# Will this change to a Trainium2 kernel pass its check?

The kernel runs 3 model parts in a row (w2v, aftf, olmo1) on the 8 cores of one Trainium2 chip. It is written with Tile and Bass and kept as a source tree under src/, which a build step joins into one file. The check builds it, runs it in the instruction-level simulator with the race detector on, and compares the outputs with a reference. The source before the change passes.

## The change

~~~diff
--- a/src/aftf/enter.py
+++ b/src/aftf/enter.py
@@ -8,8 +8,12 @@
     with section(K, "enter_aftf") as s:
         ready = norms.mean_var(s, nc, sc)
         s.dve.wait(norms.rstd(s, nc, sc, EPS, a["power"][0:64, 0:1], ready))
-        s.pool.wait(s.dve.tick(norms.normalize(nc, a["zg2"][:, :], x[:, :], sc)))
-        s.pool.tick(nc.gpsimd.tensor_tensor(out=a["xC"][:, :], in0=x[:, :], in1=a["bo2"][:, :], op=ALU.add))
+        s.dve.tick(norms.normalize(nc, a["zg2"][:, :], x[:, :], sc))
         s.last(s.dve, x, a["zg2"], a["stg2"])
-        s.last(s.pool, x, a["xC"], a["bo2"], a["power"])
+        s.last(s.pool, a["power"])
+def residual(K, x):
+    a = K.A
+    with section(K, "residual_aftf") as s:
+        s.pool.tick(K.nc.gpsimd.tensor_tensor(out=a["xC"][:, :], in0=x[:, :], in1=a["bo2"][:, :], op=ALU.add))
+        s.last(s.pool, x, a["xC"], a["bo2"])
 
--- a/src/aftf/mix.py
+++ b/src/aftf/mix.py
@@ -41,6 +41,7 @@
         both = s.dve.tick(nc.vector.scalar_tensor_tensor(out=hvT[:, :], in0=v, scalar=vec[:, BV : BV + 1], in1=heT[:, :], op0=ALU.add, op1=ALU.mult))
         he = flip(K, s, a.half(3)[:, 0:512], heT, heN, heavy, s.dve, nc.vector.tensor_copy)
         hv = flip(K, s, a.half(0)[:, 0:512], hvT, hvN, both, s.act, nc.scalar.copy)
+        nc.scalar.activation(out=a["warm"][:, :], in_=a["power"][:, :], func=ACTF.Sigmoid)
         s.dve.wait(weigh(K, s, 4, heN, he))
         part = s.dve.tick(nc.vector.reciprocal(rden[:, :], a.bank(4)))
         q, full = project(K, s, 2, "wq2")
@@ -56,5 +57,5 @@
         s.dve.tick(step)
         s.last(s.pe, a["x1_d"], a["wk2"], a["wv2"], a["wq2"], a["bkrow"], a["ones"], a["ident"], a["nearT"])
         s.last(s.dve, heT, hvT, sig, heN, hvN, rden, a["mix2_s"], vec, m, *a.pair[0:3])
-        s.last(s.act, heT, hvN, sig, vec, m, a.pair[0], a.pair[1])
+        s.last(s.act, heT, hvN, sig, vec, m, a["warm"], a["power"], a.pair[0], a.pair[1])
 
--- a/src/common/mlp.py
+++ b/src/common/mlp.py
@@ -31,11 +31,13 @@
 def down(K, s, p, banks, tiles, dve=True):
     nc, a, T = K.nc, K.A, p.T
     w, hid = a[p.wdn], a[p.hid]
-    s.pe.wait(*banks.emptied[-1:])
+    ready = banks.emptied[-1:]
+    s.pe.wait(*banks.emptied[-2 * len(chunks(T)) : -len(chunks(T))])
     for j in tiles:
         for r0, nr in chunks(T):
             ps = banks.take(nr * T)
             for k in range(4):
+                s.pe.wait(*ready if k == 3 else ())
                 mm = nc.tensor.matmul(ps, lhsT=w[:, k, 128 * j : 128 * j + 128], rhs=hid[:, k, r0 * T : r0 * T + nr * T], start=k == 0, stop=k == 3)
             e, copy = (s.dve, nc.vector.tensor_copy) if dve and banks.i % 2 == 0 else (s.act, nc.scalar.copy)
             e.wait(s.pe.tick(mm))
--- a/src/schedule.py
+++ b/src/schedule.py
@@ -38,25 +38,24 @@
         rest = qkv.Rest(K, load.project(K) + load.kept(K) + load.up(K) + load.down(K) + load.after(K) + olmo1_load.vectors(K))
         attend.steps(K, both, 12, rest, head=lambda s: w2v_enter.tiles(K, s))
         scatter(K, "mixA_d", "mixA_s")
-        attend.steps(K, both, 4, rest, loads={0: olmo1_load.gate_up(K, "up00", "up01", "gate00"), 3: olmo1_load.gate_up(K, "gate01")})
+        attend.steps(K, both, 3, rest, kept=attend.FLIPS, loads={0: olmo1_load.gate_up(K, "up00", "up01", "gate00"), 2: olmo1_load.gate_up(K, "gate01")})
         project.matmuls(K, A)
         project.statistics(K, A)
         aftf_load.columns(K)
         project.norm(K, A)
         project.columns(K, A)
         gather(K, "hA_d", "hA_s")
-        attend.steps(K, both, 6)
+        attend.steps(K, both, 5, rest)
         project.bias(K, A)
         tables.load(K, ACTF.Gelu_apprx_tanh)
         olmo1_load.cast(K)
         fold = olmo1_fold.Fold(K, 0)
         olmo1_fold.steps(K, fold)
-        mlp.run(K, A, range(4), loads=aftf_load.positions(K) + aftf_load.early(K) + aftf_load.after(K) + aftf_load.up(K) + aftf_load.down(K))
-        mlp.run(K, A, downs=range(4), dve=False)
+        mlp.run(K, A, range(4), range(4), dve=False, loads=aftf_load.positions(K) + aftf_load.early(K) + aftf_load.after(K) + aftf_load.up(K))
         scatter(K, "pA_d0", "pA_s0")
         mlp.run(K, A, downs=range(4, 8), dve=False)
         pA = scatter(K, "pA_d1", "pA_s1", later=True)
-        attend.steps(K, both, 4)
+        attend.steps(K, both, 6)
         near.weigh(K)
         pA()
         scatter(K, "mixB_d", "mixB_s")
@@ -66,6 +65,7 @@
         enter.run(K, a["yA"])
         project.columns(K, aftf_groups.ENTER)
         x1 = gather(K, "x1_d", "x1_s", later=True)
+        enter.residual(K, a["yA"])
         project.matmuls(K, B)
         project.statistics(K, B)
         project.norm(K, B)
@@ -75,8 +75,9 @@
         project.bias(K, B)
         mix.run(K, aftf_load.late(K)[1:])
         scatter(K, "mix2_d", "mix2_s")
+        tables.load(K, ACTF.Gelu_apprx_tanh)
         mlp.run(K, B, (0, 1))
-        project.matmuls(K, P, olmo1_load.gate_up(K, "up11", "up10"))
+        project.matmuls(K, P, aftf_load.down(K) + olmo1_load.gate_up(K, "up11"))
         project.statistics(K, P)
         project.norm(K, P)
         mlp.run(K, B, (2,))
@@ -84,12 +85,10 @@
             project.columns(K, p)
             gather(K, p.hd, p.h)
         project.bias(K, P)
-        fold = olmo1_fold.Fold(K, 1)
-        olmo1_fold.steps(K, fold, 8)
         mlp.run(K, B, (3,), (0, 1), dve=False)
     with exchange.round_of(K, 7, "p2_0_d0", "p2_0_d1", "z3_d", "pB_d0", "pB_d1", "y0_root", "y1_root0"):
         stores.send_stripes(K, a["y0_root"], w2v.A.stripes, a["yA"])
-        mlp.run(K, C, range(4), range(4), loads=olmo1_load.gate_up(K, "gate10"))
+        mlp.run(K, C, range(4), range(4), loads=olmo1_load.gate_up(K, "gate10", "up10"))
         scatter(K, "p2_0_d0", "p2_0_s0")
         mlp.run(K, C, downs=range(4, 8))
         scatter(K, "p2_0_d1", "p2_0_s1")
@@ -102,7 +101,7 @@
         mlp.run(K, B, downs=(7,))
         mlp.run(K, D, range(4))
         tables.load(K, ACTF.Silu)
-        olmo1_fold.steps(K, fold)
+        olmo1_fold.steps(K, olmo1_fold.Fold(K, 1))
         z3()
         scatter(K, "pB_d0", "pB_s0")
         scatter(K, "pB_d1", "pB_s1")
--- a/src/w2v/qkv.py
+++ b/src/w2v/qkv.py
@@ -39,7 +39,7 @@
     return cols.rearrange("p (i two) -> p i two", two=2)[:, :, odd]
 class Rest:
     CHUNKS = {2: (2, 1), 3: (2, 1), 4: (2, 1), 5: (2, 1), 8: (1, 1), 9: (1, 0), 12: (0, 1), 13: (0, 1), 14: (0, 1)}
-    WARM = {0: 3, 1: 7, 6: 2, 7: 2, 12: 2, 13: 2, 14: 2, 15: 2}
+    WARM = {0: 3, 1: 7, 6: 2, 7: 2}
     NEEDS = (5, 10, 11, 15)
     def __init__(self, K, loads):
         self.K, self.h0, self.h1, self.marks, self.loads = K, K.A["h0_0"], K.A["h0_1"], [], loads
~~~

## Review

The diff alters the order and arguments of steps in src/schedule.py, among them attend.steps, mlp.run, tables.load and the folds. What stands around the changed hunks, in which rounds, and in what order do loads come?

~~~text
$ cat -n src/schedule.py | sed -n '20,99p'
20	    nc = tc.nc
21	    with nc.sbuf_tensor("arena", [128, arena.SIZE // 4], arena.F32) as slab:
22	        K = Kernel(tc, ins, outs, arena.Arena(nc, slab, PLAN))
23	        with tc.manual_schedule():
24	            stages(K)
25	def stages(K):
26	    a, load_ = K.A, K.stream.issue
27	    A, B, (C, D), P = GROUP["A"], GROUP["B"], aftf_groups.STRIPES, aftf_groups.PROJECT
28	    load_(K, "first", load.first(K))
29	    load.entered(K)
30	    consts.make(K)
31	    qkv.zeros(K)
32	    load_(K, "late_rows", load.late_rows(K) + aftf_load.rows(K))
33	    K.read_rank()
34	    with exchange.round_of(K, 6, "h0_1", "mixA_d", "mixB_d", "hA_d", "pA_d0", "pA_d1"):
35	        w2v_enter.rows_first(K)
36	        gather(K, "h0_1", "h0_s")
37	        both = attend.Attend(K, (w2v.A, w2v.B))
38	        rest = qkv.Rest(K, load.project(K) + load.kept(K) + load.up(K) + load.down(K) + load.after(K) + olmo1_load.vectors(K))
39	        attend.steps(K, both, 12, rest, head=lambda s: w2v_enter.tiles(K, s))
40	        scatter(K, "mixA_d", "mixA_s")
41	        attend.steps(K, both, 4, rest, loads={0: olmo1_load.gate_up(K, "up00", "up01", "gate00"), 3: olmo1_load.gate_up(K, "gate01")})
42	        project.matmuls(K, A)
43	        project.statistics(K, A)
44	        aftf_load.columns(K)
45	        project.norm(K, A)
46	        project.columns(K, A)
47	        gather(K, "hA_d", "hA_s")
48	        attend.steps(K, both, 6)
49	        project.bias(K, A)
50	        tables.load(K, ACTF.Gelu_apprx_tanh)
51	        olmo1_load.cast(K)
52	        fold = olmo1_fold.Fold(K, 0)
53	        olmo1_fold.steps(K, fold)
54	        mlp.run(K, A, range(4), loads=aftf_load.positions(K) + aftf_load.early(K) + aftf_load.after(K) + aftf_load.up(K) + aftf_load.down(K))
55	        mlp.run(K, A, downs=range(4), dve=False)
56	        scatter(K, "pA_d0", "pA_s0")
57	        mlp.run(K, A, downs=range(4, 8), dve=False)
58	        pA = scatter(K, "pA_d1", "pA_s1", later=True)
59	        attend.steps(K, both, 4)
60	        near.weigh(K)
61	        pA()
62	        scatter(K, "mixB_d", "mixB_s")
63	    with exchange.round_of(K, 5, "x1_d", "hB_d", "mix2_d", "h2_d0", "h2_d1"):
64	        finish.run(K, A, ("stg2", 0), aftf_load.late(K)[:1])
65	        near.flip(K)
66	        enter.run(K, a["yA"])
67	        project.columns(K, aftf_groups.ENTER)
68	        x1 = gather(K, "x1_d", "x1_s", later=True)
69	        project.matmuls(K, B)
70	        project.statistics(K, B)
71	        project.norm(K, B)
72	        project.columns(K, B)
73	        x1()
74	        gather(K, "hB_d", "hB_s")
75	        project.bias(K, B)
76	        mix.run(K, aftf_load.late(K)[1:])
77	        scatter(K, "mix2_d", "mix2_s")
78	        mlp.run(K, B, (0, 1))
79	        project.matmuls(K, P, olmo1_load.gate_up(K, "up11", "up10"))
80	        project.statistics(K, P)
81	        project.norm(K, P)
82	        mlp.run(K, B, (2,))
83	        for p in (C, D):
84	            project.columns(K, p)
85	            gather(K, p.hd, p.h)
86	        project.bias(K, P)
87	        fold = olmo1_fold.Fold(K, 1)
88	        olmo1_fold.steps(K, fold, 8)
89	        mlp.run(K, B, (3,), (0, 1), dve=False)
90	    with exchange.round_of(K, 7, "p2_0_d0", "p2_0_d1", "z3_d", "pB_d0", "pB_d1", "y0_root", "y1_root0"):
91	        stores.send_stripes(K, a["y0_root"], w2v.A.stripes, a["yA"])
92	        mlp.run(K, C, range(4), range(4), loads=olmo1_load.gate_up(K, "gate10"))
93	        scatter(K, "p2_0_d0", "p2_0_s0")
94	        mlp.run(K, C, downs=range(4, 8))
95	        scatter(K, "p2_0_d1", "p2_0_s1")
96	        mlp.run(K, B, downs=(2, 3, 4))
97	        finish.run(K, C, ("stg2", 2), olmo1_load.gate_up(K, "gate11"))
98	        olmo1_enter.run(K, a["y2"])
99	        mlp.run(K, B, downs=(5, 6))
~~~

src/schedule.py lines 39, 41, 48 and 59 give 12+4+6+4 attend steps before the change, against 12+3+5+6 after it. Where in src/ are the names of the diff (FLIPS, warm, power, xC, bo2, up10) placed or used?

~~~text
$ grep -rnE 'FLIPS|kept=|"warm"|"power"|"xC"|"bo2"|up10|fold\.|def (down|load|positions|steps)\b|PLAN\b' src
src/olmo1/plan.py:3:AT = {"gate00": 0, "gate01": 8, "up00": 46, "up01": 54, "gate10": 16, "gate11": 86, "up10": 8, "up11": 54}
src/olmo1/plan.py:4:SPAN = {"gate00": (3, 15), "up00": (3, 15), "gate01": (3, 6), "up01": (3, 6), "gate10": (13, 16), "up10": (8, 16), "gate11": (13, 16), "up11": (8, 16)}
src/olmo1/plan.py:6:PLAN = {
src/olmo1/fold.py:29:def steps(K, fold, n=None):
src/olmo1/fold.py:30:    left = len(fold.todo) + 1 - fold.i
src/olmo1/fold.py:34:    with section(K, f"fold{fold.c}{fold.i}") as s:
src/olmo1/fold.py:35:        fold.into(s)
src/olmo1/fold.py:37:            fold.step()
src/olmo1/enter.py:9:        s.dve.wait(norms.rstd(s, nc, sc, EPS, a["power"][0:32, 0:1], ready))
src/olmo1/enter.py:12:        s.last(s.pool, a["power"])
src/olmo1/load.py:13:def down(K, *names):
src/schedule.py:18:PLAN = {**consts.PLAN, **w2v_plan.PLAN, **aftf_plan.PLAN, **olmo1_plan.PLAN}
src/schedule.py:22:        K = Kernel(tc, ins, outs, arena.Arena(nc, slab, PLAN))
src/schedule.py:52:        fold = olmo1_fold.Fold(K, 0)
src/schedule.py:53:        olmo1_fold.steps(K, fold)
src/schedule.py:79:        project.matmuls(K, P, olmo1_load.gate_up(K, "up11", "up10"))
src/schedule.py:87:        fold = olmo1_fold.Fold(K, 1)
src/schedule.py:88:        olmo1_fold.steps(K, fold, 8)
src/schedule.py:105:        olmo1_fold.steps(K, fold)
src/common/warm.py:8:    with section(K, "warm") as s:
src/common/tables.py:2:def load(K, func):
src/common/tables.py:4:        s.act.tick(K.nc.scalar.activation(out=K.A["warm"][:, :], in_=K.A["power"][:, :], func=func))
src/common/tables.py:5:        s.last(s.act, K.A["warm"], K.A["power"])
src/common/mlp.py:31:def down(K, s, p, banks, tiles, dve=True):
src/common/project.py:28:        norms.rstd(s, nc, sc, p.eps, a["power"][0:T, 0:1], norms.mean_var(s, nc, sc, ready))
src/common/project.py:30:        s.last(s.pool, a["power"], a[p.scratch])
src/common/consts.py:3:PLAN = {
src/common/consts.py:5:    "power": (203 * KB + 256, (128, 8), F32, 0, 17),
src/common/consts.py:6:    "warm": (203 * KB + 288, (128, 8), F32, 0, 17),
src/common/consts.py:11:    K.nc.gpsimd.memset(K.A["power"][:, :], -0.5)
src/common/consts.py:12:    K.nc.scalar.copy(K.A["warm"][:, :], K.A["power"][:, :])
src/aftf/groups.py:4:PROJECT = SimpleNamespace(T=MINE, mix="mix2_d", w="wo2", bias_row=None, halves=(0, 2), xb="xC", x="xC", z="zg2", scratch="stg2", row=1, eps=EPS, after="bd2")
src/aftf/groups.py:8:        wdn="wdn2", ps=f"p2_{h}_s", pd=f"p2_{h}_d", x="xC", y="y2",
src/aftf/plan.py:3:PLAN = {
src/aftf/plan.py:22:    "xC": (110 * KB, (64, 1024), F32, 8, 15),
src/aftf/plan.py:30:    "bo2": (199 * KB, (64, 1024), BF16, 5, 8),
src/aftf/enter.py:10:        s.dve.wait(norms.rstd(s, nc, sc, EPS, a["power"][0:64, 0:1], ready))
src/aftf/enter.py:12:        s.pool.tick(nc.gpsimd.tensor_tensor(out=a["xC"][:, :], in0=x[:, :], in1=a["bo2"][:, :], op=ALU.add))
src/aftf/enter.py:14:        s.last(s.pool, x, a["xC"], a["bo2"], a["power"])
src/aftf/load.py:19:    return [(K.A[n], K.A[n][:, :], K.ins["aftf_" + src][:].unsqueeze(0).broadcast_to([64, 1024])) for n, src in (("bo2", "b_o"), ("bd2", "b_mdown"))]
(55 lines in all)
~~~

The output stopped before all 55 lines, so no full list was shown. It put xC at 110 KB for phases 8 to 15, bo2 at 199 KB for phases 5 to 8, up10 at 8 KB and up11 at 54 KB. For attend and for hid: what lies where, until which phase, in src/w2v/plan.py?

~~~text
$ cat -n src/w2v/plan.py | sed -n '1,60p'
1	from src.common.types import BF16, F32
2	KB = 1024
3	PLAN = {
4	    **{f"xt{t}": ((46 + 2 * t) * KB, (128, 1024), BF16, 0, 0) for t in range(5)},
5	    "xe1": (56 * KB, (80, 1024), BF16, 0, 0),
6	    "sq": (147 * KB + 512, (128, 4, 1024), BF16, 0, 0),
7	    "h0_s": (58 * KB, (128, 8, 80), BF16, 0, 1),
8	    "h0_0": (0, (128, 8, 640), BF16, 0, 2),
9	    "h0_1": (10 * KB, (128, 8, 640), BF16, 0, 2),
10	    "wq1": (121 * KB, (128, 8, 128), BF16, 0, 2),
11	    "wk1": (123 * KB, (128, 8, 128), BF16, 0, 2),
12	    "wv1": (125 * KB, (128, 8, 128), BF16, 0, 2),
13	    "vT": (190 * KB, (128, 640), BF16, 1, 2),
14	    "qA": (135 * KB, (128, 512), BF16, 0, 6),
15	    "qB": (136 * KB, (128, 768), BF16, 0, 6),
16	    "kT0": (137 * KB + 512, (128, 1280), BF16, 0, 5),
17	    "kT1": (159 * KB, (128, 1280), BF16, 0, 5),
18	    "v": (140 * KB, (128, 10, 128), BF16, 0, 6),
19	    "p0": (142 * KB + 512, (128, 640), BF16, 2, 6),
20	    "p1": (142 * KB + 1792, (128, 640), BF16, 2, 6),
21	    "p2": (142 * KB + 3072, (128, 640), BF16, 2, 6),
22	    "p3": (142 * KB + 4352, (128, 640), BF16, 2, 6),
23	    **{f"pT{i}": ((181 * KB, 147 * KB + 512)[i // 2] + 4480 * (i % 2), (128, 5, 448), BF16, 2, 6) for i in range(4)},
24	    "wo1": (70 * KB, (128, 8, 1024), BF16, 0, 7),
25	    "wup1": (86 * KB, (128, 8, 512), BF16, 0, 9),
26	    "wdn1": (94 * KB, (128, 4, 1024), BF16, 0, 11),
27	    "xA": (102 * KB, (64, 1024), F32, 0, 8),
28	    "xB": (106 * KB, (96, 1024), F32, 0, 13),
29	    "xAb": (110 * KB, (64, 1024), BF16, 0, 5),
30	    "xBb": (195 * KB, (96, 1024), BF16, 0, 9),
31	    "mixA_s": (114 * KB, (128, 8, 64), BF16, 2, 4),
32	    "mixA_d": (115 * KB, (128, 8, 64), BF16, 0, 4),
33	    "mixB_s": (116 * KB, (128, 8, 96), BF16, 3, 7),
34	    "mixB_d": (117 * KB + 512, (128, 8, 96), BF16, 0, 7),
35	    "hA_s": (121 * KB, (128, 8, 64), BF16, 4, 6),
36	    "hB_s": (122 * KB, (128, 8, 96), BF16, 7, 9),
37	    "hA_d": (127 * KB, (128, 8, 512), BF16, 0, 6),
38	    "hB_d": (143 * KB, (128, 8, 768), BF16, 7, 9),
39	    "hidA": (159 * KB, (128, 4, 512), BF16, 6, 6),
40	    "hidB": (159 * KB, (128, 4, 768), BF16, 9, 11),
41	    **{f"pA_s{h}": (165 * KB + 4096 * h, (128, 8, 256), BF16, 6, 8) for h in range(2)},
42	    **{f"pA_d{h}": (173 * KB + 4096 * h, (128, 8, 256), BF16, 0, 8) for h in range(2)},
43	    **{f"pB_s{h}": (181 * KB + 6144 * h, (128, 8, 384), BF16, 11, 13) for h in range(2)},
44	    **{f"pB_d{h}": (143 * KB + 6144 * h, (128, 8, 384), BF16, 11, 13) for h in range(2)},
45	    "yA": (193 * KB, (64, 1024), BF16, 8, 10),
46	    "yB": (195 * KB, (96, 1024), BF16, 13, 14),
47	    "rows0": (22 * KB, (1, 2304), BF16, 0, 0),
48	    "rows1": (27 * KB, (1, 2688), BF16, 0, 1),
49	    "vec0": (198 * KB + 576, (128, 18), F32, 0, 2),
50	    "vec1": (197 * KB, (128, 40), F32, 0, 13),
51	    "bo1": (66 * KB, (1, 1024), BF16, 0, 7),
52	    "bd1": (68 * KB, (96, 1024), BF16, 0, 13),
53	    "st1": (62 * KB + 512, (128, 6, 16), F32, 0, 1),
54	    "stg1": (197 * KB + 768, (128, 2, 16), F32, 4, 13),
55	    "att1": (63 * KB, (128, 22, 4), F32, 2, 6),
56	    "zg": (64 * KB, (96, 1024), BF16, 4, 7),
57	}
~~~

Of src/aftf/plan.py only line 3, line 22 for xC and line 30 for bo2 are printed, so the neighbours of these tiles are unknown. Which other tiles share the bytes of xC, bo2 and the mlp weights, and in which phases?

~~~text
$ cat -n src/aftf/plan.py | sed -n '1,65p'
1	from src.common.types import BF16, F32
2	KB = 1024
3	PLAN = {
4	    "pos": (42 * KB, (128, 4, 512), BF16, 6, 9),
5	    "nearT": (156 * KB + 256, (128, 1280), BF16, 0, 10),
6	    "wq2": (22 * KB, (128, 8, 128), BF16, 6, 10),
7	    "wk2": (24 * KB, (128, 8, 128), BF16, 6, 10),
8	    "wv2": (20 * KB, (128, 8, 128), BF16, 6, 10),
9	    "wup2": (26 * KB, (128, 8, 512), BF16, 6, 14),
10	    "wdn2": (34 * KB, (128, 4, 1024), BF16, 6, 14),
11	    "wo2": (165 * KB, (128, 8, 1024), BF16, 9, 12),
12	    "x1_s": (123 * KB + 512, (128, 8, 64), BF16, 8, 10),
13	    "x1_d": (135 * KB, (128, 8, 512), BF16, 7, 10),
14	    "heT": (62 * KB, (128, 512), BF16, 10, 10),
15	    "hvT": (63 * KB, (128, 512), BF16, 10, 10),
16	    "sig": (64 * KB, (128, 512), BF16, 10, 10),
17	    "heN": (65 * KB, (128, 4, 128), BF16, 10, 10),
18	    "hvN": (66 * KB, (128, 4, 128), BF16, 10, 10),
19	    "rden": (114 * KB, (128, 512), F32, 10, 10),
20	    "mix2_s": (119 * KB, (128, 8, 64), BF16, 10, 12),
21	    "mix2_d": (120 * KB, (128, 8, 64), BF16, 10, 12),
22	    "xC": (110 * KB, (64, 1024), F32, 8, 15),
23	    "zg2": (205 * KB, (64, 1024), BF16, 8, 15),
24	    **{f"h2_s{h}": (124 * KB + 512 + 512 * h, (128, 8, 32), BF16, 12, 14) for h in range(2)},
25	    **{f"h2_d{h}": ((127 + 4 * h) * KB, (128, 8, 256), BF16, 10, 14) for h in range(2)},
26	    **{f"hid2_{h}": ((155 + 2 * h) * KB, (128, 4, 256), BF16, 14, 14) for h in range(2)},
27	    **{f"p2_{h}_s{j}": ((165 + 8 * h + 2 * j) * KB, (128, 8, 128), BF16, 14, 15) for h in range(2) for j in range(2)},
28	    **{f"p2_{h}_d{j}": ((169 + 8 * h + 2 * j) * KB, (128, 8, 128), BF16, 13, 15) for h in range(2) for j in range(2)},
29	    "y2": (42 * KB, (64, 1024), BF16, 15, 17),
30	    "bo2": (199 * KB, (64, 1024), BF16, 5, 8),
31	    "bd2": (201 * KB, (64, 1024), BF16, 5, 15),
32	    "vec2": (197 * KB + 160, (128, 40), F32, 0, 15),
33	    "rows2": (32 * KB + 256, (1, 4992), BF16, 0, 5),
34	    "stg2": (197 * KB + 512, (128, 3, 16), F32, 4, 15),
35	    "negmax": (198 * KB + 512, (128, 8), F32, 0, 10),
36	    "bkrow": (198 * KB + 128, (1, 128), BF16, 0, 10),
37	}
~~~

src/w2v/plan.py lines 17 and 39 put kT1 at 159 KB (phases 0 to 5) and hidA at 159 KB (phase 6), so an attend step moved behind mlp A could read lost keys. In aftf/plan.py, wdn2 at 34 KB overlaps rows2 at 32 KB. Which lines write or read kT and FLIPS?

~~~text
$ grep -rnE 'kT|FLIPS|kept|def |range\(26|blocks|hid[A2B]' src/w2v
src/w2v/config.py:12:    def tokens(self):
src/w2v/config.py:15:    def mine(self):
src/w2v/config.py:19:def rows(ap, first, step, start, n):
src/w2v/groups.py:4:def names(g, banks):
src/w2v/plan.py:16:    "kT0": (137 * KB + 512, (128, 1280), BF16, 0, 5),
src/w2v/plan.py:17:    "kT1": (159 * KB, (128, 1280), BF16, 0, 5),
src/w2v/plan.py:39:    "hidA": (159 * KB, (128, 4, 512), BF16, 6, 6),
src/w2v/plan.py:40:    "hidB": (159 * KB, (128, 4, 768), BF16, 9, 11),
src/w2v/enter.py:9:def rows_first(K):
src/w2v/enter.py:52:def tiles(K, s):
src/w2v/enter.py:77:def sums_of(K, s, t):
src/w2v/enter.py:81:def normalize(K, s, t, ready):
src/w2v/enter.py:85:def chunk(K, t, k, n=128):
src/w2v/enter.py:88:def flip(K, s, t, *ready):
src/w2v/enter.py:94:def emptied(K, s, g, full):
src/w2v/enter.py:97:def halves(s):
src/w2v/enter.py:99:def empty(K, s, clock, out, in_, k, full):
src/w2v/enter.py:106:def row_columns(K, s, ready):
src/w2v/enter.py:120:def keys_of(K, s, g, ready):
src/w2v/enter.py:124:def biased(K, s, g, full):
src/w2v/enter.py:127:def queries_of(K, s, g, *free):
src/w2v/enter.py:131:def asking(K, s, g, full):
src/w2v/enter.py:134:def values_of(K, s, t, bank, *free):
src/w2v/attend.py:5:def units(g, b):
src/w2v/attend.py:8:def pieces(g, b):
src/w2v/attend.py:14:FLIPS = (4, 6)
src/w2v/attend.py:17:    def __init__(self, K, groups):
src/w2v/attend.py:22:    def into(self, s):
src/w2v/attend.py:24:    def ends(self, i):
src/w2v/attend.py:29:    def at(self, i):
src/w2v/attend.py:31:    def step(self, rest=None):
src/w2v/attend.py:46:            self.flipped.append(flip(K, s, i - 3, FLIPS[(i - 3) % 2], self.scaled[i - 3], self.copied[-2:-1]))
src/w2v/attend.py:48:            self.flipped.append((self.flipped[-1][0], FLIPS[(i - 3) % 2]))
src/w2v/attend.py:58:def weigh(K, s, unit, i, pair_free, p_free):
src/w2v/attend.py:67:            rows, kT = slice(64 * e1, 64 * e1 + 64), a[f"kT{e1}"]
src/w2v/attend.py:69:            step = nc.tensor.matmul(out, lhsT=q[:, cols], rhs=kT[:, c : c + 320], start=True, stop=True)
src/w2v/attend.py:74:    s.last(s.pe, q, a["kT0"], a["kT1"])
src/w2v/attend.py:77:def scale(K, s, i, ready):
src/w2v/attend.py:84:def flip(K, s, i, bank, ready, bank_free):
src/w2v/attend.py:91:def copy(K, s, unit, i, ready, bank):
(69 lines in all)
~~~

The question here is how the mlp's up and down steps take banks, wait for hid and end their sections, in src/common/mlp.py.

~~~text
$ cat -n src/common/mlp.py | sed -n '1,75p'
1	from src.common.section import section
2	from src.common.types import ACTF
3	def chunks(T):
4	    n = 8 if 8 * T <= 512 else 4
5	    return [(r, n) for r in range(0, 8, n)]
6	class Banks:
7	    def __init__(self, K, s):
8	        self.K, self.s, self.i, self.emptied = K, s, 0, []
9	    def take(self, n):
10	        self.s.pe.wait(*self.emptied[-2:-1] if self.i > 1 else ())
11	        self.i += 1
12	        return self.K.A.bank(6 + (self.i - 1) % 2)[:, 0:n]
13	    def give(self, mark):
14	        self.emptied.append(mark)
15	        return mark
16	def up(K, s, p, banks, tiles):
17	    nc, a, T = K.nc, K.A, p.T
18	    h, w, hid = a[p.hd], a[p.wup], a[p.hid]
19	    for j in tiles:
20	        for r0, nr in chunks(T):
21	            ps = banks.take(nr * T)
22	            for k in range(8):
23	                cols = h[:, r0 : r0 + nr, T * k : T * k + T]
24	                mm = nc.tensor.matmul(ps, lhsT=w[:, k, 128 * j : 128 * j + 128], rhs=cols, start=k == 0, stop=k == 7)
25	            s.act.wait(s.pe.tick(mm))
26	            b, out = a[p.vec][:, p.bup + j : p.bup + j + 1], hid[:, j, r0 * T : r0 * T + nr * T]
27	            s.last(s.pe, h, w)
28	            s.last(s.act, hid, a[p.vec], a.pair[3])
29	            banks.give(s.act.tick(nc.scalar.activation(out=out, in_=ps, func=ACTF.Gelu_apprx_tanh, bias=b)))
30	            yield
31	def down(K, s, p, banks, tiles, dve=True):
32	    nc, a, T = K.nc, K.A, p.T
33	    w, hid = a[p.wdn], a[p.hid]
34	    s.pe.wait(*banks.emptied[-1:])
35	    for j in tiles:
36	        for r0, nr in chunks(T):
37	            ps = banks.take(nr * T)
38	            for k in range(4):
39	                mm = nc.tensor.matmul(ps, lhsT=w[:, k, 128 * j : 128 * j + 128], rhs=hid[:, k, r0 * T : r0 * T + nr * T], start=k == 0, stop=k == 3)
40	            e, copy = (s.dve, nc.vector.tensor_copy) if dve and banks.i % 2 == 0 else (s.act, nc.scalar.copy)
41	            e.wait(s.pe.tick(mm))
42	            out = a[f"{p.ps}{j // 4}"]
43	            s.last(s.pe, w, hid)
44	            s.last(e, out, a.pair[3])
45	            banks.give(e.tick(copy(out[:, r0 : r0 + nr, T * (j % 4) : T * (j % 4) + T], ps.rearrange("p (s t) -> p s t", t=T))))
46	            yield
47	def run(K, p, ups=(), downs=(), loads=(), dve=True):
48	    a = K.A
49	    with section(K, f"mlp_{p.hid}_{len(ups)}{len(downs)}") as s:
50	        banks = Banks(K, s)
51	        for steps in (up(K, s, p, banks, ups), down(K, s, p, banks, downs, dve)):
52	            for _ in steps:
53	                if banks.i == 1:
54	                    K.stream.put(K, s, loads, (s.pe, 1))
~~~

The grep named kT at src/w2v/attend.py line 67, read by pe; src/common/mlp.py lines 16 to 54 show the hid tiles and bank waits. For kT1 against hidA at 159 KB, and for kept=attend.FLIPS: which steps read kT, and which banks does FLIPS name?

~~~text
$ cat -n src/w2v/attend.py | sed -n '1,80p'
1	from src.common.section import section
2	from src.common.types import ACTF, ALU, AX
3	from src.w2v.config import BLOCK
4	from src.w2v.load import BV
5	def units(g, b):
6	    q0, n = g.spans[b]
7	    return [(g, b, e, q0 + 128 * i, 128 * i) for i in range(n // 128) for e in range(2)] + [(g, b, None, q0 + n - 64, n - 64)]
8	def pieces(g, b):
9	    q, end = g.spans[b][0], sum(g.spans[b])
10	    while q < end:
11	        stop = min(end, (q // 256 + 1) * 256)
12	        yield q - g.spans[b][0], q // 256, q % 256 // 32, (stop - q) // 32
13	        q = stop
14	FLIPS = (4, 6)
15	BREAK = 2
16	class Attend:
17	    def __init__(self, K, groups):
18	        self.K, self.s, self.i = K, None, 0
19	        first, second = ([u for b in range(2) for u in units(g, b)] for g in groups)
20	        self.todo = first + [None] * BREAK + second
21	        self.exps, self.scaled, self.flipped, self.copied, self.mixed = [], [], [], [], []
22	    def into(self, s):
23	        self.s = s
24	    def ends(self, i):
25	        if not 0 <= i < len(self.todo) or not self.todo[i]:
26	            return False
27	        after = self.todo[i + 1] if i + 1 < len(self.todo) else None
28	        return not after or after[:2] != self.todo[i][:2]
29	    def at(self, i):
30	        return self.todo[i] if 0 <= i < len(self.todo) else None
31	    def step(self, rest=None):
32	        K, s, i, n = self.K, self.s, self.i, len(self.todo)
33	        if self.at(i - 4):
34	            self.copied.append(copy(K, s, self.todo[i - 4], i - 4, *self.flipped[i - 4]))
35	        elif 0 <= i - 4 < n:
36	            self.copied.append(self.copied[-1])
37	        if rest:
38	            rest.go(s, i, 0)
39	        if self.at(i):
40	            self.exps.append(weigh(K, s, self.todo[i], i, self.exps[-2:-1], [m for m, _ in self.flipped[i - 4 : i - 3]]))
41	        elif i < n:
42	            self.exps.append(self.exps[-1])
43	        if rest:
44	            rest.go(s, i, 1)
45	        if self.at(i - 3):
46	            self.flipped.append(flip(K, s, i - 3, FLIPS[(i - 3) % 2], self.scaled[i - 3], self.copied[-2:-1]))
47	        elif 0 <= i - 3 < n:
48	            self.flipped.append((self.flipped[-1][0], FLIPS[(i - 3) % 2]))
49	        if rest:
50	            rest.go(s, i, 2)
51	        if self.at(i - 1):
52	            self.scaled.append(scale(K, s, i - 1, self.exps[i - 1]))
53	        elif 0 <= i - 1 < n:
54	            self.scaled.append(self.scaled[-1])
55	        if self.ends(i - 4):
56	            self.mixed.append(mix(K, s, *self.todo[i - 4][:2], self.copied[-2:], self.mixed[-1:]))
57	        self.i += 1
58	def weigh(K, s, unit, i, pair_free, p_free):
59	    nc, a = K.nc, K.A
60	    g, b, e, q0, _ = unit
61	    q, pair, p, att = a["q" + g.name], a.pair[i % 2], a[f"p{i % 4}"], a["att1"]
62	    st = att[:, i, :]
63	    s.pe.wait(*pair_free)
64	    for half in range(2):
65	        c = BLOCK * b + 320 * half
66	        for e1 in (0, 1) if e is None else (e,):
67	            rows, kT = slice(64 * e1, 64 * e1 + 64), a[f"kT{e1}"]
68	            out, cols = (pair[rows, half, 0:320], slice(q0, q0 + 64)) if e is None else (pair[:, half, 0:320], slice(q0, q0 + 128))
69	            step = nc.tensor.matmul(out, lhsT=q[:, cols], rhs=kT[:, c : c + 320], start=True, stop=True)
70	    s.dve.wait(s.pe.tick(step))
71	    top = s.dve.tick(nc.vector.tensor_reduce(out=st[:, 0:1], in_=pair[:, :, 0:320], axis=AX.XY, op=ALU.max, negate=True))
72	    s.act.wait(top, *p_free)
73	    out = p[:, :].rearrange("p (h c) -> p h c", h=2)
74	    s.last(s.pe, q, a["kT0"], a["kT1"])
75	    s.last(s.act, pair, att, p)
76	    return s.act.tick(nc.scalar.activation(out=out, in_=pair[:, :, 0:320], func=ACTF.Exp, bias=st[:, 0:1], scale=1.0, accum_out=st[:, 1:2]))
77	def scale(K, s, i, ready):
78	    nc, p, att = K.nc, K.A[f"p{i % 4}"], K.A["att1"]
79	    st = att[:, i, :]
80	    s.dve.wait(ready)
~~~

The WARM table of src/w2v/qkv.py loses its entries 12 to 15 while one more attend call gets rest: what do CHUNKS, WARM and NEEDS index, and what happens after the sixteenth step?

~~~text
$ cat -n src/w2v/qkv.py | sed -n '1,80p'
1	from src.common import warm
2	from src.common.types import ACTF, ALU
3	from src.w2v.config import BLOCK
4	from src.w2v.load import BK, BQ
5	def features(K, ps, w, cols):
6	    for k in range(8):
7	        step = K.nc.tensor.matmul(ps, lhsT=K.A[w][:, k, :], rhs=cols(k), start=k == 0, stop=k == 7)
8	    return step
9	def values(K, ps, cols):
10	    for k in range(8):
11	        step = K.nc.tensor.matmul(ps, lhsT=cols(k), rhs=K.A["wv1"][:, k, :], start=k == 0, stop=k == 7)
12	    return step
13	def zeros(K):
14	    for e in range(2):
15	        K.nc.gpsimd.memset(K.A[f"kT{e}"][64 - 64 * e : 128 - 64 * e, :], 0.0)
16	def keys(K, s, clock, c, n, ps, full):
17	    nc = K.nc
18	    clock.wait(full)
19	    for e in range(2):
20	        kT, rows = K.A[f"kT{e}"], slice(64 * e, 64 * e + 64)
21	        out, bias = kT[rows, c : c + n], K.A["vec0"][rows, BK : BK + 1]
22	        if clock is s.act:
23	            step = nc.scalar.activation(out=out, in_=ps[rows, :], func=ACTF.Identity, bias=bias)
24	        else:
25	            step = nc.vector.tensor_scalar(out=out, in0=ps[rows, :], scalar1=bias, scalar2=None, op0=ALU.add)
26	        s.last(clock, kT, K.A["vec0"])
27	    return clock.tick(step)
28	def queries(K, s, g, c, n, ps, full):
29	    q, b = K.A["q" + g], K.A["vec0"][:, BQ : BQ + 1]
30	    s.dve.wait(full)
31	    s.last(s.dve, q, K.A["vec0"])
32	    return s.dve.tick(K.nc.vector.tensor_scalar(out=q[:, c : c + n], in0=ps, scalar1=b, scalar2=0.125, op0=ALU.add, op1=ALU.mult))
33	def valued(K, s, clock, t, n, ps, full):
34	    clock.wait(full)
35	    s.last(clock, K.A["v"])
36	    copy = K.nc.scalar.copy if clock is s.act else K.nc.vector.tensor_copy
37	    return clock.tick(copy(K.A["v"][:, t : t + n, :], ps.rearrange("p (t f) -> p t f", f=128)))
38	def parity(cols, odd):
39	    return cols.rearrange("p (i two) -> p i two", two=2)[:, :, odd]
40	class Rest:
41	    CHUNKS = {2: (2, 1), 3: (2, 1), 4: (2, 1), 5: (2, 1), 8: (1, 1), 9: (1, 0), 12: (0, 1), 13: (0, 1), 14: (0, 1)}
42	    WARM = {0: 3, 1: 7, 6: 2, 7: 2, 12: 2, 13: 2, 14: 2, 15: 2}
43	    NEEDS = (5, 10, 11, 15)
44	    def __init__(self, K, loads):
45	        self.K, self.h0, self.h1, self.marks, self.loads = K, K.A["h0_0"], K.A["h0_1"], [], loads
46	        self.free = {5: [], 7: []}
47	        self.pieces = self.all()
48	    def go(self, s, i, place):
49	        K, self.s = self.K, s
50	        n = self.CHUNKS.get(i, (0, 0))[place] if place < 2 else 0
51	        for _ in range(n):
52	            next(self.pieces)
53	        if not place and i in self.NEEDS:
54	            s.pe.wait(*self.marks)
55	        if place == 2 and i in self.WARM:
56	            bank = 7 if 5 < i < 12 else 5
57	            s.pe.wait(*self.free[bank])
58	            warm.matmuls(K, K.A.bank(bank), self.WARM[i])
59	            s.last(s.pe, K.A["ident"], K.A.pair[bank // 2])
60	    def project(self, bank, cols, w, tokens, by, block=1):
61	        ps = self.K.A.bank(bank)[:, cols]
62	        self.s.pe.wait(*self.free[bank])
63	        for k in range(8):
64	            step = self.K.nc.tensor.matmul(ps, lhsT=self.K.A[w][:, k, :], rhs=tokens(k), start=k == 0, stop=k == 7)
65	            if k < 7 and k % by == by - 1:
66	                yield
67	        self.full = self.s.pe.tick(step)
68	        self.s.last(self.s.pe, self.K.A[w], self.K.A[f"h0_{block}"])
69	    def ready(self, bank, mark):
70	        self.free[bank] = [mark]
71	        self.s.last(mark[0], self.K.A.pair[bank // 2])
72	        self.marks.append(mark)
73	    def all(self):
74	        K, h0, h1 = self.K, self.h0, self.h1
75	        first, rest = (lambda k: h1[:, :, 80 * k : 80 * k + 64]), (lambda k: h1[:, :, 80 * k + 64 : 80 * k + 80])
76	        five, seven = K.A.bank(5), K.A.bank(7)
77	        yield from self.project(7, slice(0, 512), "wk1", first, 2)
78	        K.stream.put(K, self.s, self.loads, self.full)
79	        self.ready(7, keys(K, self.s, self.s.act, BLOCK, 512, seven, self.full))
80	        yield
~~~

src/w2v/attend.py lines 40, 67 and 74: every weigh step reads kT1 or kT0; the new 12+3+5 steps leave step 20 and 21 for behind mlp A, where hidA lies on kT1. qkv.py lines 41 to 43 key CHUNKS, WARM, NEEDS by step. How does the arena place a tile and order it against its overlapping predecessors?

~~~text
$ grep -rnE . src/common/arena.py
1:from src.common.types import BF16, F32
2:SIZE = 207 * 1024
3:PAIRS = 4
4:ROOT = {"y0_root": [1280, 1024], "y1_root0": [256, 1024], "y1_root1": [256, 1024], "y2_root0": [256, 1536], "y2_root1": [256, 512]}
5:def width(shape, dtype):
6:    n = 4 if dtype == F32 else 2
7:    for d in shape[1:]:
8:        n *= d
9:    return n
10:def check(plan):
11:    rows = [(o, o + width(s, t), a, b, n) for n, (o, s, t, a, b) in plan.items()]
12:    for i, (lo, hi, a, b, n) in enumerate(rows):
13:        assert hi <= SIZE and lo % 32 == 0, f"{n} ends at {hi}"
14:        for lo2, hi2, a2, b2, n2 in rows[:i]:
15:            assert hi <= lo2 or hi2 <= lo or b < a2 or b2 < a, f"{n} and {n2} share bytes in stages {max(a, a2)}..{min(b, b2)}"
16:class Arena:
17:    def __init__(self, nc, slab, plan):
18:        check(plan)
19:        base = nc.lookup_mloc(slab).addr
20:        self.t = {n: nc.alloc_sbuf_tensor_at(n, list(s), t, offset=base + o) for n, (o, s, t, _, _) in plan.items()}
21:        for name, shape in ROOT.items():
22:            self.t[name] = nc.dram_tensor(name, shape, BF16)
23:        self.pair = [nc.alloc_psum_tensor(f"pair{i}", [128, 2, 512], F32) for i in range(PAIRS)]
24:    def __getitem__(self, name):
25:        return self.t[name]
26:    def bank(self, i):
27:        return self.pair[i // 2][:, i % 2, :]
28:    def half(self, i):
29:        return self.pair[i // 2][:, i % 2, :].bitcast(BF16)
~~~

How does a section turn s.last and ticks into waits, in src/common/section.py, imported at src/w2v/attend.py line 1?

~~~text
$ cat -n src/common/section.py | sed -n '1,80p'
1	from contextlib import contextmanager
2	ENGINES = ("tensor", "scalar", "vector", "gpsimd")
3	def whole(t):
4	    return t[tuple(slice(None) for _ in t.shape)]
5	class Clock:
6	    def __init__(self, section, engine, sem):
7	        self.section, self.engine, self.sem, self.n, self.seen = section, engine, sem, 0, {}
8	    def tick(self, step):
9	        step.then_inc(self.sem, 1)
10	        self.n += 1
11	        return self, self.n
12	    def wait(self, *marks):
13	        for clock, n in marks:
14	            if clock.section is self.section and self.seen.get(clock, 0) < n:
15	                self.seen[clock] = n
16	                self.engine.wait_ge(clock.sem, n)
17	class Section:
18	    def __init__(self, nc, sems, done):
19	        self.done, self.at_end, self.loads = done, {}, {}
20	        self.sp = Clock(self, nc.sync, None)
21	        self.clocks = [Clock(self, getattr(nc, e), sem) for e, sem in zip(ENGINES, sems)]
22	        self.pe, self.act, self.dve, self.pool = self.clocks
23	    def free(self, mark, *tensors):
24	        self.done.setdefault((mark[0].sem, mark[1]), []).extend(map(whole, tensors))
25	    def last(self, clock, *tensors):
26	        for t in tensors:
27	            self.at_end[clock, t.name] = t
28	    def close(self):
29	        for (clock, _), t in self.at_end.items():
30	            self.free((clock, clock.n), t)
31	        for c in self.clocks:
32	            if c.n:
33	                self.done.setdefault((c.sem, c.n), [])
34	@contextmanager
35	def section(K, name):
36	    done = {}
37	    with K.nc.named_scope(name), K.tc.tile_critical(name=name, done=done):
38	        s = Section(K.nc, K.sems, done)
39	        yield s
40	        s.close()
~~~

arena.py lines 10 to 15 compare tiles that share bytes by the stages written in the plans, and line 20 allocates each tile at a fixed offset, so kT1 and hidA get the same bytes whatever the real order is. Step 20 and 21 decide the read: how many units do the spans of w2v.A and w2v.B give, and is BLOCK 640?

~~~text
$ grep -rnE 'spans|BLOCK\b.*=|MINE|hid=|SimpleNamespace|names\(|def steps|kept|range\(n\)|w2v\.B\b' src/w2v
src/w2v/config.py:4:BLOCK, BLOCKS, TOKENS = 640, 2, 1280
src/w2v/config.py:10:    spans: tuple
src/w2v/groups.py:1:from types import SimpleNamespace
src/w2v/groups.py:4:def names(g, banks):
src/w2v/groups.py:6:    return SimpleNamespace(
src/w2v/groups.py:8:        after="bd1", banks=banks, hd=f"h{n}_d", wup="wup1", hid="hid" + n, bup=BUP, wdn="wdn1", ps=f"p{n}_s", pd=f"p{n}_d", y="y" + n, at=0,
src/w2v/groups.py:10:GROUP = {"A": names(A, (5, 7)), "B": names(B, (4, 5))}
src/w2v/attend.py:6:    q0, n = g.spans[b]
src/w2v/attend.py:9:    q, end = g.spans[b][0], sum(g.spans[b])
src/w2v/attend.py:12:        yield q - g.spans[b][0], q // 256, q % 256 // 32, (stop - q) // 32
src/w2v/attend.py:103:    nc, a, n = K.nc, K.A, g.spans[b][1]
src/w2v/attend.py:117:def steps(K, attend, n, rest=None, kept=FLIPS[:1], head=None, loads={}):
src/w2v/attend.py:122:        for i in range(n):
src/w2v/attend.py:126:    assert len(attend.copied) == len(attend.flipped) or attend.flipped[-1][1] in kept, "the transposes of a paused unit would be lost"
src/w2v/load.py:24:def kept(K):
src/w2v/qkv.py:51:        for _ in range(n):
~~~

The definition of attend.steps and its kept parameter, passed as attend.FLIPS in the diff, lie behind line 80 of src/w2v/attend.py: how does it carry the banks over a section's end, and how does it count steps?

~~~text
$ cat -n src/w2v/attend.py | sed -n '84,150p'
84	def flip(K, s, i, bank, ready, bank_free):
85	    nc, p, ps = K.nc, K.A[f"p{i % 4}"], K.A.half(bank)
86	    s.pe.wait(ready, *bank_free)
87	    for r in range(5):
88	        step = nc.tensor.transpose(ps[:, 128 * r : 128 * r + 128], p[:, 128 * r : 128 * r + 128], K.A["ident"][:, :])
89	    s.last(s.pe, p, K.A["ident"], K.A.pair[bank // 2])
90	    return s.pe.tick(step), bank
91	def copy(K, s, unit, i, ready, bank):
92	    nc, a = K.nc, K.A
93	    _, b, e, _, c = unit
94	    cols = a.half(bank)[:, 0:640].rearrange("p (r t) -> p r t", r=5)
95	    clock, put = (s.dve, nc.vector.tensor_copy) if i % 4 == 3 else (s.act, nc.scalar.copy)
96	    clock.wait(ready)
97	    for e1 in (0, 1) if e is None else (e,):
98	        pT, n = a[f"pT{2 * b + e1}"], 64 if e is None else 128
99	        step = put(pT[:, :, c : c + n], cols[:, :, 64 * e1 : 64 * e1 + 64] if e is None else cols)
100	        s.last(clock, pT, a.pair[bank // 2])
101	    return clock.tick(step)
102	def mix(K, s, g, b, ready, bank_free):
103	    nc, a, n = K.nc, K.A, g.spans[b][1]
104	    out, mixed = a.bank(5)[:, 0:n], a[f"mix{g.name}_s"]
105	    s.pe.wait(*ready, *bank_free)
106	    for r in range(5):
107	        for e in range(2):
108	            rows, pT = slice(64 * e, 64 * e + 64), a[f"pT{2 * b + e}"]
109	            step = nc.tensor.matmul(out[rows, :], lhsT=a["v"][:, 5 * b + r, rows], rhs=pT[:, r, 0:n], start=r == 0, stop=r == 4)
110	            s.last(s.pe, pT, a["v"])
111	    s.dve.wait(s.pe.tick(step))
112	    for c, h, s0, ns in pieces(g, b):
113	        dst, src = mixed[:, s0 : s0 + ns, 32 * h : 32 * h + 32], out[:, c : c + 32 * ns].rearrange("p (s i) -> p s i", i=32)
114	        step = nc.vector.tensor_scalar(out=dst, in0=src, scalar1=a["vec1"][:, BV : BV + 1], scalar2=None, op0=ALU.add)
115	    s.last(s.dve, mixed, a["vec1"], a.pair[2])
116	    return s.dve.tick(step)
117	def steps(K, attend, n, rest=None, kept=FLIPS[:1], head=None, loads={}):
118	    with section(K, f"attend{attend.i}") as s:
119	        if head:
120	            head(s)
121	        attend.into(s)
122	        for i in range(n):
123	            attend.step(rest)
124	            if i in loads:
125	                K.stream.put(K, s, loads[i], (s.pe, s.pe.n))
126	    assert len(attend.copied) == len(attend.flipped) or attend.flipped[-1][1] in kept, "the transposes of a paused unit would be lost"
~~~

The last result showed FLIPS[:1] as the default kept and each section named by attend.i; it did not show the spans, so the unit count rests on att1's 22 rows and the old total of 26 steps. The question for the check: does step 20 read kT1 after hidA was written?

## Verdict

1. The change splits the attend steps 12+3+5+6 where src/schedule.py had 12+4+6+4. Both total 26, but 20 instead of 22 now stand before mlp A.
2. Step i runs weigh for unit i (attend.py 39-40). att1 has 22 rows indexed by i (plan.py 55), so units likely end at 21, with four steps of drain. The spans were not read.
3. Before, steps 20 and 21 preceded mlp A. Now they follow it. weigh reads kT0 or kT1 at BLOCK*b onward (lines 65-69). The last unit of a block has e None and reads both, so at least step 21 reads kT1, from byte 1280 to 2560 in block 1.
4. kT1 and hidA both start at 159 KB (w2v/plan.py 17, 39). mlp.up writes hidA with Gelu, 1024 bytes per tile j, so tiles 1 and 2 each lie partly on those keys. arena.check compares declared stages, 0-5 against 6, and line 20 allocates fixed offsets, so the check of the plan does not see the late read. No line rewrites the keys in the new order.
5. Paused transposes: after 15 steps unit 11 sits in bank 6, allowed by kept; after 20, unit 16 sits in bank 4, outside mlp's banks 6 and 7. The banks 5 and 7 given for group A (groups.py 10) also miss bank 6.
6. mlp.down waits for the second last tile, then for the last at k == 3; closed for A. The split B case relies on section order, open.
7. Open: the residual move, the warm activation and the load moves. The heaviest risk is point 4: the read finds another tensor's bytes.

Forecast: bad read.

## The check

~~~text
tile_stack_w2v_aftf_olmo1.py: 39 modules, 1463 lines
E   concourse.bass_interp.WorkerFailure: Worker process crashed during simulation: 1 (exit code 1), 2 (exit code 1), 3 (exit code 1), 4 (exit code 1), 5 (exit code 1), 6 (exit code 1), 7 (exit code 1), 8 (exit code 1)
E   Worker 1 raised RuntimeError: Attempt to read data for sbuf tensor timed_kernel/kT1_116 (id: 29) accessed memory that's potentially conflicting with
E     - timed_kernel/hidA_141 (debug: Some(OpDebugInfo(OpDebugInfoData { op_name: None, tensorizer_id: None, filename: Some("tile_stack_w2v_aftf_olmo1.py"), lineno: Some(423), bass_funcname: Some("common_arena__Arena.__init__"), kernel_name: Some("test_tile_stack_w2v_aftf_olmo1:timed_kernel"), 
E    [len(self.mem_ids) = 154]
E   caused by RuntimeError: in instruction I-1539: OpDebugInfo(OpDebugInfoData { op_name: None, tensorizer_id: None, filename: Some("tile_stack_w2v_aftf_olmo1.py"), lineno: Some(927), bass_funcname: Some("w2v_attend__weigh"), kernel_name: Some("test_tile_stack_w2v_aftf_olmo1:timed_kernel/attend20"), 
E   (The other workers' errors are in this exception's `raised`, and on stderr.)
1 failed
~~~

## Finding the cause

The run names the open question's answer: attend20 reads kT1 over hidA. The listed plans show 110 to 112 KB held by xAb to stage 5 and 110 to 114 KB by xC from stage 8, so hidA could lie there. Does the plan in olmo1 put a tile on those bytes?

~~~text
$ grep -rnE '^ +.*KB.*\(.*(BF16|F32)|AT\[|SPAN\[' src/olmo1/plan.py
7:    **{n: (o * KB, (128, 8, 512), BF16, *SPAN[n]) for n, o in AT.items()},
8:    **{n: (o * KB, (128, 2, 2048), BF16, since, 17) for n, (o, since) in DOWN.items()},
9:    **{f"ft0{i}": ((16 + i) * KB, (128, 512), BF16, 6, 12) for i in range(3)},
10:    **{f"ft1{i}": ((102 + i) * KB, (128, 512), BF16, 9, 16) for i in range(3)},
11:    "z3_s": (67 * KB, (128, 8, 32), BF16, 15, 16),
12:    "z3_d": (135 * KB, (128, 8, 256), BF16, 11, 16),
13:    **{f"hid3_s{q}": ((62 + q) * KB, (128, 2, 256), BF16, 16, 17) for q in range(4)},
14:    "sg0": (193 * KB, (128, 256), F32, 16, 16),
15:    "sg1": (194 * KB, (128, 256), F32, 16, 16),
16:    "y1T": (66 * KB, (128, 256), BF16, 15, 17),
17:    "p3_s0": (102 * KB, (128, 8, 384), BF16, 17, 17),
18:    "p3_s1": (114 * KB, (128, 8, 128), BF16, 17, 17),
19:    "p3_d0": (127 * KB, (128, 8, 384), BF16, 16, 17),
20:    "p3_d1": (133 * KB, (128, 8, 128), BF16, 16, 17),
21:    "y3T0": (67 * KB, (128, 384), BF16, 17, 17),
22:    "y3T1": (66 * KB + 512, (128, 128), BF16, 17, 17),
23:    "y3_0": (121 * KB, (32, 1536), BF16, 17, 17),
24:    "y3_1": (124 * KB, (32, 512), BF16, 17, 17),
25:    "vec3": (197 * KB + 320, (128, 16), F32, 0, 15),
26:    "vec3_b": (197 * KB + 384, (128, 16), BF16, 0, 5),
~~~

Which bytes and stages does src/common/consts.py claim, and does any lie in 110 to 114 KB?

~~~text
$ grep -rnE . src/common/consts.py
1:from src.common.types import ALU, BF16, F32
2:KB = 1024
3:PLAN = {
4:    "ident": (203 * KB, (128, 128), BF16, 0, 17),
5:    "power": (203 * KB + 256, (128, 8), F32, 0, 17),
6:    "warm": (203 * KB + 288, (128, 8), F32, 0, 17),
7:    "ones": (204 * KB, (1, 512), BF16, 0, 17),
8:    "ident_f": (64 * KB + 512, (128, 128), F32, 0, 0),
9:}
10:def make(K):
11:    K.nc.gpsimd.memset(K.A["power"][:, :], -0.5)
12:    K.nc.scalar.copy(K.A["warm"][:, :], K.A["power"][:, :])
13:    nc, f, b = K.nc, K.A["ident_f"], K.A["ident"]
14:    nc.gpsimd.memset(f[:, :], 0.0)
15:    nc.gpsimd.affine_select(out=f[:, :], in_=f[:, :], pattern=[[-1, 128]], compare_op=ALU.not_equal, fill=1.0, base=0, channel_multiplier=1)
16:    nc.gpsimd.tensor_copy(b[:, :], f[:, :])
17:    nc.gpsimd.memset(K.A["ones"][:, :], 1.0)
~~~

w2v/plan.py line 29 ends xAb at stage 5. Where are xAb and hidA named in src/?

~~~text
$ grep -rnE 'xAb|xBb|hidA|\.xb\b|"x.*b"|\.hid\b|nearT|159' src
src/common/mlp.py:18:    h, w, hid = a[p.hd], a[p.wup], a[p.hid]
src/common/mlp.py:33:    w, hid = a[p.wdn], a[p.hid]
src/common/mlp.py:51:    with section(K, f"mlp_{p.hid}_{len(ups)}{len(downs)}") as s:
src/common/project.py:21:    x, xb, sc = a[p.x], a[p.xb], a[p.scratch][0:T, p.row, :]
src/aftf/mix.py:25:        out, near = K.A.bank(bank)[:, 128 * r : 512], K.A["nearT"][:, columns(r)]
src/aftf/mix.py:58:        s.last(s.pe, a["x1_d"], a["wk2"], a["wv2"], a["wq2"], a["bkrow"], a["ones"], a["ident"], a["nearT"])
src/aftf/near.py:20:    pos, nearT = a["pos"], a["nearT"]
src/aftf/near.py:29:            emptied.append(s.act.tick(nc.scalar.copy(nearT[:, columns(r)], ps[:, 128 * r : 512])))
src/aftf/near.py:31:        s.last(s.act, nearT, a.pair[3])
src/aftf/plan.py:5:    "nearT": (156 * KB + 256, (128, 1280), BF16, 0, 10),
src/w2v/groups.py:7:        T=g.mine, mix=f"mix{n}_d", w="wo1", bias_row="bo1", halves=((0, 2), (6, 7))["AB".index(n)], xb=f"x{n}b", x="x" + n, z="zg", h=f"h{n}_s", scratch="stg1", row="AB".index(n), vec="vec1", gain=GM, bias=BM, eps=EPS,
src/w2v/plan.py:17:    "kT1": (159 * KB, (128, 1280), BF16, 0, 5),
src/w2v/plan.py:29:    "xAb": (110 * KB, (64, 1024), BF16, 0, 5),
src/w2v/plan.py:30:    "xBb": (195 * KB, (96, 1024), BF16, 0, 9),
src/w2v/plan.py:39:    "hidA": (159 * KB, (128, 4, 512), BF16, 6, 6),
src/w2v/plan.py:40:    "hidB": (159 * KB, (128, 4, 768), BF16, 9, 11),
src/w2v/load.py:27:        t = K.A[f"x{g.name}b"]
~~~

Neither src/olmo1/plan.py lines 9 to 26 nor consts.py places anything in 110 to 114 KB at stage 6, but line 8 takes its offsets from DOWN, not yet printed. Which offsets and stages does DOWN hold?

~~~text
$ cat -n src/olmo1/plan.py | sed -n '1,9p'
1	from src.common.types import BF16, F32
2	KB = 1024
3	AT = {"gate00": 0, "gate01": 8, "up00": 46, "up01": 54, "gate10": 16, "gate11": 86, "up10": 8, "up11": 54}
4	SPAN = {"gate00": (3, 15), "up00": (3, 15), "gate01": (3, 6), "up01": (3, 6), "gate10": (13, 16), "up10": (8, 16), "gate11": (13, 16), "up11": (8, 16)}
5	DOWN = {"dn00": (70, 13), "dn01": (78, 13), "dn10": (165, 16), "dn11": (26, 16)}
6	PLAN = {
7	    **{n: (o * KB, (128, 8, 512), BF16, *SPAN[n]) for n, o in AT.items()},
8	    **{n: (o * KB, (128, 2, 2048), BF16, since, 17) for n, (o, since) in DOWN.items()},
9	    **{f"ft0{i}": ((16 + i) * KB, (128, 512), BF16, 6, 12) for i in range(3)},
~~~

The grep ties xb to src/common/project.py line 21. In which step is xAb last used, before or after mlp A?

~~~text
$ cat -n src/common/project.py | sed -n '1,60p'
1	from src.common import norms
2	from src.common.section import section
3	from src.common.types import ACTF, ALU
4	def matmuls(K, p, loads=()):
5	    nc, a, T = K.nc, K.A, p.T
6	    mix, w = a[p.mix], a[p.w]
7	    with section(K, "project_" + p.x) as s:
8	        for half, bank in enumerate(p.halves):
9	            ps, cols = a.bank(bank)[0:T, :], slice(512 * half, 512 * half + 512)
10	            if p.bias_row:
11	                nc.tensor.matmul(ps, lhsT=a["ones"][0:1, 0:T], rhs=a[p.bias_row][0:1, cols], start=True, stop=False)
12	                s.last(s.pe, a["ones"], a[p.bias_row])
13	            for r in range(8):
14	                mm = nc.tensor.matmul(ps, lhsT=mix[:, r, :], rhs=w[:, r, cols], start=r == 0 and not p.bias_row, stop=r == 7)
15	                if half == r == 0:
16	                    K.stream.put(K, s, loads, s.pe.tick(mm))
17	            s.free(s.pe.tick(mm), a.pair[bank // 2])
18	        s.last(s.pe, mix, w)
19	def statistics(K, p):
20	    nc, a, T = K.nc, K.A, p.T
21	    x, xb, sc = a[p.x], a[p.xb], a[p.scratch][0:T, p.row, :]
22	    with section(K, "stats_" + p.x) as s:
23	        for half, bank in enumerate(p.halves):
24	            ps, cols = a.bank(bank), slice(512 * half, 512 * half + 512)
25	            s.dve.wait(s.dve.tick(nc.vector.tensor_tensor(out=x[:, cols], in0=xb[:, cols], in1=ps[0:T, :], op=ALU.add)))
26	            s.last(s.dve, a.pair[bank // 2])
27	            ready = s.dve.tick(nc.vector.bn_stats(out=sc[:, 2 + 6 * half : 8 + 6 * half], in_=x[:, cols]))
28	        norms.rstd(s, nc, sc, p.eps, a["power"][0:T, 0:1], norms.mean_var(s, nc, sc, ready))
29	        s.last(s.dve, x, xb)
30	        s.last(s.pool, a["power"], a[p.scratch])
31	def norm(K, p):
32	    nc, a, T = K.nc, K.A, p.T
33	    x, z, sc = a[p.x], a[p.z], a[p.scratch][0:T, p.row, :]
34	    with section(K, "norm_" + p.x) as s:
35	        s.dve.tick(norms.normalize(nc, z[0:T, :], x[:, :], sc))
36	        s.last(s.dve, x, z, a[p.scratch])
37	def bias(K, p):
38	    x, after = K.A[p.x], K.A[p.after]
39	    with section(K, "bias_" + p.x) as s:
40	        s.pool.tick(K.nc.gpsimd.tensor_tensor(out=x[:, :], in0=x[:, :], in1=after[0 : p.T, :], op=ALU.add))
41	        s.last(s.pool, x, after)
42	def columns(K, p):
43	    nc, a, T = K.nc, K.A, p.T
44	    z, h, vec = a[p.z], a[p.h], a[p.vec]
45	    with section(K, "columns_" + p.h) as s:
46	        for half, clock in enumerate((s.dve, s.act)):
47	            ps, chunks = a.half(p.banks[half]), (range(5), range(5, 8))[half]
48	            for i, k in enumerate(chunks):
49	                x = z[p.at : p.at + T, :].rearrange("p (f k) -> p f k", k=8)[:, :, k]
50	                step = nc.tensor.transpose(ps[:, T * i : T * i + T], x, a["ident"][p.at : p.at + T, p.at : p.at + T])
51	            clock.wait(s.pe.tick(step))
52	            for i, k in enumerate(chunks):
53	                g, b = vec[:, p.gain + k : p.gain + k + 1], vec[:, p.bias + k : p.bias + k + 1]
54	                out, in_ = h[:, k, :], ps[:, T * i : T * i + T]
55	                if half:
56	                    step = nc.scalar.activation(out=out, in_=in_, func=ACTF.Identity, bias=b, scale=g)
57	                else:
58	                    step = nc.vector.tensor_scalar(out=out, in0=in_, scalar1=g, scalar2=b, op0=ALU.mult, op1=ALU.add)
59	            clock.tick(step)
60	            s.last(clock, h, vec, a.pair[p.banks[half] // 2])
~~~

DOWN in src/olmo1/plan.py line 5 gives 70, 78, 165 and 26 KB, all from stage 13 on; project.py lines 21 to 29 read xAb in stats_xA, ahead of mlp A. The question for the run: does moving hidA to 110 KB let step 20 and later steps find the keys?

The message names kT1 read in w2v weigh, section attend20, on bytes last written through hidA. src/w2v/plan.py lines 17 and 39 place both at 159 KB, kT1 to stage 5 and hidA in stage 6. In src/schedule.py 12+4+6 = 22 attend steps used to run before mlp A. The change makes them 12+3+5 = 20, so weigh (attend.py lines 67 to 69) still reads keys at step 20 after mlp.up has written hidA. The plan was not changed with the order, so arena.check, which compares declared stages, passed. The keys must live through stage 6, and hidA, 4096 bytes, needs other bytes. 110 to 114 KB are free then: xAb ends at stage 5, its read in project.statistics standing before mlp A, and xC starts at stage 8.

~~~diff
--- a/src/w2v/plan.py
+++ b/src/w2v/plan.py
@@ -13,8 +13,8 @@
     "vT": (190 * KB, (128, 640), BF16, 1, 2),
     "qA": (135 * KB, (128, 512), BF16, 0, 6),
     "qB": (136 * KB, (128, 768), BF16, 0, 6),
-    "kT0": (137 * KB + 512, (128, 1280), BF16, 0, 5),
-    "kT1": (159 * KB, (128, 1280), BF16, 0, 5),
+    "kT0": (137 * KB + 512, (128, 1280), BF16, 0, 6),
+    "kT1": (159 * KB, (128, 1280), BF16, 0, 6),
     "v": (140 * KB, (128, 10, 128), BF16, 0, 6),
     "p0": (142 * KB + 512, (128, 640), BF16, 2, 6),
     "p1": (142 * KB + 1792, (128, 640), BF16, 2, 6),
@@ -36,7 +36,7 @@
     "hB_s": (122 * KB, (128, 8, 96), BF16, 7, 9),
     "hA_d": (127 * KB, (128, 8, 512), BF16, 0, 6),
     "hB_d": (143 * KB, (128, 8, 768), BF16, 7, 9),
-    "hidA": (159 * KB, (128, 4, 512), BF16, 6, 6),
+    "hidA": (110 * KB, (128, 4, 512), BF16, 6, 6),
     "hidB": (159 * KB, (128, 4, 768), BF16, 9, 11),
     **{f"pA_s{h}": (165 * KB + 4096 * h, (128, 8, 256), BF16, 6, 8) for h in range(2)},
     **{f"pA_d{h}": (173 * KB + 4096 * h, (128, 8, 256), BF16, 0, 8) for h in range(2)},
~~~

The plan check should accept the new stages and offset, attend20 should read its own keys in kT1, and the kernel should likely pass. The remaining doubt is whether a second fault of the change, in the moved loads or the residual, was hidden behind this one.

~~~text
tile_stack_w2v_aftf_olmo1.py: 39 modules, 1463 lines
Relative error of output 0 in the simulator: 3.680e-03
Relative error of output 1 in the simulator: 4.888e-03
Relative error of output 2 in the simulator: 5.939e-03
1 passed
~~~

The fix was run again with one part left out at a time (lines of the changed kernel):
- src/w2v/plan.py:16: not needed, the check passes without it.
- src/w2v/plan.py:39: needed, the last part left.

What is left of the fix, which passes:

~~~diff
--- a/src/w2v/plan.py
+++ b/src/w2v/plan.py
@@ -36,7 +36,7 @@
     "hB_s": (122 * KB, (128, 8, 96), BF16, 7, 9),
     "hA_d": (127 * KB, (128, 8, 512), BF16, 0, 6),
     "hB_d": (143 * KB, (128, 8, 768), BF16, 7, 9),
-    "hidA": (159 * KB, (128, 4, 512), BF16, 6, 6),
+    "hidA": (110 * KB, (128, 4, 512), BF16, 6, 6),
     "hidB": (159 * KB, (128, 4, 768), BF16, 9, 11),
     **{f"pA_s{h}": (165 * KB + 4096 * h, (128, 8, 256), BF16, 6, 8) for h in range(2)},
     **{f"pA_d{h}": (173 * KB + 4096 * h, (128, 8, 256), BF16, 0, 8) for h in range(2)},
~~~

## Why

In src/w2v/plan.py kT1 (declared for stages 0 to 5) and hidA (stage 6) both started at 159 KB. src/schedule.py ran 12+4+6 = 22 attend steps before mlp A; the change runs 12+3+5 = 20, so weigh in section attend20 read kT1 after mlp.up had written hidA. The failed run names kT1 and hidA as potentially conflicting in that section. Moving hidA alone to 110 KB made the check pass, while kT1 was still declared to stage 5: arena.check compares declared stages, not the order of the calls in src/schedule.py.

To carry away: kT1 and hidA on the same bytes passed while the weigh steps that read kT1 stood before mlp A, failed once such a step stood behind it, and in that new order the kernel passed with hidA on other bytes.

Read before the verdict: src/schedule.py:20-99, src/w2v/plan.py:1-60, src/aftf/plan.py:1-65, src/common/mlp.py:1-75, src/w2v/attend.py:1-80, src/w2v/qkv.py:1-80, src/common/section.py:1-80, src/w2v/attend.py:84-150.
